# Will this change to a Trainium2 kernel pass its check?

The kernel runs 3 model parts in a row (bertl, mixerl, mpt1b) on the 8 cores of one Trainium2 chip. It is written with Tile and Bass and kept as a source tree under src/, which a build step joins into one file. The check builds it, runs it in the instruction-level simulator with the race detector on, and compares the outputs with a reference. The source before the change passes.

## The change

~~~diff
--- a/src/bertl/attention.py
+++ b/src/bertl/attention.py
@@ -54,7 +54,6 @@
         s.ends(s.pe.last(), *(a[n] for n in ("wq", "wk", "wv", "xT0", "xT1")))
         k.max_banks = (7, 0, 6, 1, 2, 3, 4, 5, 0, 1)
         run(scores.maxima(k, 1, 1, 4))
-        k.stream.open()
         names = [f"x{j}" for j in range(10)] + [f"p{i}" for i in range(4)]
         names += ["ident", "ones", "vecs0", "cols0", "bias", "q0", "q1", "k0", "k1", "v", "bv", "nm", "part", "neg", "ls", "rec"]
         leave(k, names)
--- a/src/common/norms.py
+++ b/src/common/norms.py
@@ -1,4 +1,4 @@
-from src.common.ctx import ALU
+from src.common.ctx import ACT, ALU
 def half_stats(k, ln, h, src, *after):
     s = k.s
     s.dve.wait(*after)
@@ -18,11 +18,15 @@
     return line.mark(line.eng.tensor_scalar(out=out, in0=src, scalar1=mean, scalar2=r, op0=ALU.subtract, op1=ALU.mult))
 def affine16(k, out, t, src, mean, r, gain, bias, m, p):
     s, v = k.s, k.nc.vector
-    s.dve.wait(m)
-    s.dve.wait(s.dve.mark(v.tensor_scalar(out=t[0], in0=src, scalar1=mean, scalar2=None, op0=ALU.subtract)))
-    s.dve.wait(s.dve.mark(v.tensor_tensor(out=t[1], in0=t[0], in1=gain, op=ALU.mult)), p)
+    s.act.wait(m)
+    for n in range(2):
+        c = slice(512 * n, 512 * n + 512)
+        d = s.act.mark(k.nc.scalar.activation(out=t[0][:, c], in_=src[:, c], func=ACT.Identity, scale=-1.0, bias=mean))
+        s.dve.wait(d)
+        g = s.dve.mark(v.tensor_tensor(out=t[1][:, c], in0=t[0][:, c], in1=gain[:, c], op=ALU.mult))
+    s.dve.wait(g, p)
     s.dve.wait(s.dve.mark(v.tensor_scalar(out=t[0], in0=t[1], scalar1=r, scalar2=None, op0=ALU.mult)))
-    return s.dve.mark(v.tensor_tensor(out=out, in0=t[0], in1=bias, op=ALU.add))
+    return s.dve.mark(v.tensor_tensor(out=out, in0=bias, in1=t[0], op=ALU.subtract))
 def affine(k, line, out, t, src, mean, r, gain, bias, m=None, p=None):
     line.wait(m)
     m = line.mark(line.eng.scalar_tensor_tensor(out=t, in0=src, scalar=mean, in1=gain, op0=ALU.subtract, op1=ALU.mult))
--- a/src/common/stream.py
+++ b/src/common/stream.py
@@ -31,13 +31,11 @@
         rows = src[:, c0 : c0 + m].rearrange("(k p) m -> p k m", p=128)
         step = max(1, 1024 // m)
         return [(tensor, tensor[:, i : i + step, :], rows[:, i : i + step, :]) for i in range(0, kt, step)]
-    def _load(self, pieces, ring, gate=0):
+    def _load(self, pieces, ring, gate=False):
         k, sems, counts, done = self.k, self.rings[ring], [0] * ring, {}
         with self._section(done):
             if gate:
-                if gate > self.gates:
-                    self.open()
-                k.nc.sync.wait_ge(self.gate_sem, gate)
+                self._gate()
             for r, (tensor, out, src) in zip(self._next(ring, len(pieces)), pieces):
                 if counts[r]:
                     k.nc.sync.wait_ge(sems[r], counts[r])
@@ -46,18 +44,18 @@
                 done.setdefault((sems[r], counts[r]), []).append(tensor[:])
     def weight(self, tensor, src, c0=0):
         self._load(self._pieces(tensor, src, c0), HEAD)
-    def open(self):
+    def _gate(self):
         self.gates += 1
         self.k.nc.tensor.nop().then_inc(self.gate_sem, 1)
+        self.k.nc.sync.wait_ge(self.gate_sem, self.gates)
     def turn(self):
         with self._section({}):
-            self.open()
-            self.k.nc.sync.wait_ge(self.gate_sem, self.gates)
+            self._gate()
     def later(self, weights, order=(0,) * 4):
         pieces = [iter(self._pieces(*w)) for w in weights]
         self.waiting += [next(pieces[i]) for i in order]
-    def drip(self, n=1, opened=False):
+    def drip(self, n=1):
         if n and self.waiting:
-            self._load(self.waiting[:n], DRIP, self.gates + (not opened))
+            self._load(self.waiting[:n], DRIP, True)
             del self.waiting[:n]
 
--- a/src/schedule.py
+++ b/src/schedule.py
@@ -66,7 +66,6 @@
         k.pid = k.nc.sync.partition_id()
         k.pid_both = k.nc.partition_id([EngineType.SP, EngineType.Activation])
         link.scatter(a["recvA"][:], a["mixA"][:], "R p S t -> S p R t")
-        k.stream.drip(4, opened=True)
         residual.start_a(k)
         outproj.project_a(k)
         group_b(k, lambda k: outproj.flip(k, "A"))
@@ -92,7 +91,7 @@
         units(0, range(4))
         units(1, (0,))
         part(0)
-        units(1, (1,), 4)
+        units(1, (1,), 8)
         units(1, (2, 3))
         outproj.project_b(k)
         part(1)
@@ -102,12 +101,11 @@
         consts.columns(k, "vecs1", "cols1", 6)
         consts.selectors(k)
         residual.keep(k, "B")
-        units(2, (3,))
+        units(2, (3,), 4)
         units(3, (0,))
         part(2)
         part(3)
-        units(3, (1,), 4)
-        units(3, (2, 3))
+        units(3, (1, 2, 3))
         secondnorm.add_kept(k, "A")
         part(4)
         part(5)
@@ -126,7 +124,7 @@
 def third_link(k):
     a = k.a
     outs = (*(f"alln{c}" for c in range(4)), *(f"mrp{j}" for j in range(6)), *(f"rp{j}" for j in range(6, 10)), "palln0", "palln1")
-    with Link(k, "channels", 12, [*(a[n][:] for n in outs), k.every[0][768:1280, :], k.every[1][0:512, :]]) as link:
+    with Link(k, "channels", 11, [*(a[n][:] for n in outs), k.every[1][0:512, :]]) as link:
         behind = link.group(4)
         down(k, "wd", "hidB", 1, "part7", drips=4)
         for j in (6, 7):
@@ -187,12 +185,13 @@
         secondnorm.add_up(k, "B", [6, 7, 8, 9])
         k.stream.drip(2)
         secondnorm.second_norm(k, "B")
-        rows_out(k, link, 0, 6, 10, a["y0B"][:])
 def fourth_link(k):
     a = k.a
     assert not k.stream.waiting
     copies = ((i, j, j + 1) for i, j in (*((1, j) for j in range(4)), *((0, j) for j in range(4, 10)), (1, 4), (1, 5)))
-    with Link(k, "mpt", 15, [a[f"prp{i}"][:] for i in range(8)] + [k.every[1][512:768, :]] + [a[f"all_y2{p}{g}"][:] for p in "acb" for g in range(2)]) as link:
+    outs = [f"prp{i}" for i in range(8)] + [f"all_y2{p}{g}" for p in "acb" for g in range(2)]
+    with Link(k, "mpt", 16, [*(a[n][:] for n in outs), k.every[0][768:1280, :], k.every[1][512:768, :]]) as link:
+        rows_out(k, link, 0, 6, 10, a["y0B"][:])
         halves = [a[f"palln{h}"] for h in range(2)]
         started = [mlp.begin(k, a["pwu00"], halves, m) for m in range(2)]
         for m in range(8):
~~~

## Review

The change alters affine16, the stream gate, the drip places in the schedule, and moves rows_out from the third Link to the fourth. This look asks how stream.py holds its rings, gate semaphore and sections before the change.

~~~text
$ cat -n src/common/stream.py | sed -n '1,70p'
1	HEAD, DRIP = 12, 4
2	class Stream:
3	    def __init__(self, k):
4	        self.k, self.n, self.waiting = k, 0, []
5	        self.rings = {n: [k.tc.alloc_semaphore(f"load{n}_{i}") for i in range(n)] for n in (HEAD, DRIP)}
6	        self.turns = dict.fromkeys(self.rings, 0)
7	        self.soft = k.tc.alloc_semaphore("load_soft")
8	        self.gate_sem, self.gates = k.tc.alloc_semaphore("gate"), 0
9	    def _next(self, ring, n=1):
10	        at = self.turns[ring]
11	        self.turns[ring] += n
12	        return [(at + i) % ring for i in range(n)]
13	    def _section(self, done):
14	        self.n += 1
15	        return self.k.tc.tile_critical(name=f"load{self.n}", done=done)
16	    def load(self, tensor, parts, queue=None):
17	        sem = self.soft if queue is self.k.nc.gpsimd else self.rings[HEAD][self._next(HEAD)[0]]
18	        with self._section({(sem, 16 * len(parts)): [tensor[:]]}):
19	            for out, src in parts:
20	                (queue or self.k.nc.sync).dma_start(out=out, in_=src).then_inc(sem, 16)
21	    def indirect(self, tensors, start):
22	        with self._section({(self.soft, 16): [t[:] for t in tensors]}):
23	            start().then_inc(self.soft, 16)
24	    def rows(self, pairs):
25	        sem = self.rings[HEAD][self._next(HEAD)[0]]
26	        with self._section({(sem, 16 * len(pairs)): [t[:] for t, _ in pairs]}):
27	            for tensor, src in pairs:
28	                self.k.nc.sync.dma_start(out=tensor[0:1, :], in_=src[:].unsqueeze(0)).then_inc(sem, 16)
29	    def _pieces(self, tensor, src, c0=0):
30	        kt, m = tensor.shape[1], tensor.shape[2]
31	        rows = src[:, c0 : c0 + m].rearrange("(k p) m -> p k m", p=128)
32	        step = max(1, 1024 // m)
33	        return [(tensor, tensor[:, i : i + step, :], rows[:, i : i + step, :]) for i in range(0, kt, step)]
34	    def _load(self, pieces, ring, gate=0):
35	        k, sems, counts, done = self.k, self.rings[ring], [0] * ring, {}
36	        with self._section(done):
37	            if gate:
38	                if gate > self.gates:
39	                    self.open()
40	                k.nc.sync.wait_ge(self.gate_sem, gate)
41	            for r, (tensor, out, src) in zip(self._next(ring, len(pieces)), pieces):
42	                if counts[r]:
43	                    k.nc.sync.wait_ge(sems[r], counts[r])
44	                k.nc.sync.dma_start(out=out, in_=src).then_inc(sems[r], 16)
45	                counts[r] += 16
46	                done.setdefault((sems[r], counts[r]), []).append(tensor[:])
47	    def weight(self, tensor, src, c0=0):
48	        self._load(self._pieces(tensor, src, c0), HEAD)
49	    def open(self):
50	        self.gates += 1
51	        self.k.nc.tensor.nop().then_inc(self.gate_sem, 1)
52	    def turn(self):
53	        with self._section({}):
54	            self.open()
55	            self.k.nc.sync.wait_ge(self.gate_sem, self.gates)
56	    def later(self, weights, order=(0,) * 4):
57	        pieces = [iter(self._pieces(*w)) for w in weights]
58	        self.waiting += [next(pieces[i]) for i in order]
59	    def drip(self, n=1, opened=False):
60	        if n and self.waiting:
61	            self._load(self.waiting[:n], DRIP, self.gates + (not opened))
62	            del self.waiting[:n]
~~~

stream.py lines 34 to 62 restart the counts at zero per section, and the change takes a drip of 4 with the gate opened out of schedule.py. This look asks what drips, units and links follow in schedule.py.

~~~text
$ cat -n src/schedule.py | sed -n '80,159p'
80	def second_link(k):
81	    a = k.a
82	    outs = [a[n][:] for n in ("allxB", *(f"rp{j}" for j in range(6)), "ht", "ot")]
83	    with Link(k, "tokens", 8, [*outs, k.every[0][0:768, :]]) as link:
84	        def units(c, ms, drips=0):
85	            for m in ms:
86	                up(k, "wu", f"allxA{c}", f"hidA{c}", m, "bertl", drips)
87	        early = link.group(4)
88	        def part(j):
89	            c, at = layout.chunk(j)
90	            down(k, "wd", f"hidA{c}", at, f"part{j}")
91	            send_part(k, link, f"rp{j}", f"part{j}", early if j < 4 else None)
92	        units(0, range(4))
93	        units(1, (0,))
94	        part(0)
95	        units(1, (1,), 4)
96	        units(1, (2, 3))
97	        outproj.project_b(k)
98	        part(1)
99	        units(2, (0, 1, 2))
100	        outproj.flip_b(k)
101	        link.gather(a["allxB"][:], a["x1TB"][:], "R p k t -> S p R k t")
102	        consts.columns(k, "vecs1", "cols1", 6)
103	        consts.selectors(k)
104	        residual.keep(k, "B")
105	        units(2, (3,))
106	        units(3, (0,))
107	        part(2)
108	        part(3)
109	        units(3, (1,), 4)
110	        units(3, (2, 3))
111	        secondnorm.add_kept(k, "A")
112	        part(4)
113	        part(5)
114	        for tiles in ([0, 1, 2, 3], [4], [5]):
115	            secondnorm.add_up(k, "A", tiles)
116	        secondnorm.second_norm(k, "A")
117	        rows_out(k, link, 0, 0, 3, a["y0A"][0:48])
118	        tokennorm.norm(k)
119	        link.scatter(a["ht"][:], a["h"][:], "R (j q) (S c) -> S (R q) j c", hold=True, S=8, q=16)
120	        rows_out(k, link, 0, 3, 6, a["y0A"][48:96])
121	        for m in range(4):
122	            up(k, "wu", "allxB", "hidB", m, "bertl", drips=4 * (m == 0))
123	        down(k, "wd", "hidB", 0, "part6")
124	        tokenmix.mix(k)
125	        link.scatter(a["ot"][:], a["o2"][:], "R (S q) j c -> S (j q) (R c)", hold=True, S=8, q=16)
126	def third_link(k):
127	    a = k.a
128	    outs = (*(f"alln{c}" for c in range(4)), *(f"mrp{j}" for j in range(6)), *(f"rp{j}" for j in range(6, 10)), "palln0", "palln1")
129	    with Link(k, "channels", 12, [*(a[n][:] for n in outs), k.every[0][768:1280, :], k.every[1][0:512, :]]) as link:
130	        behind = link.group(4)
131	        down(k, "wd", "hidB", 1, "part7", drips=4)
132	        for j in (6, 7):
133	            send_part(k, link, f"rp{j}", f"part{j}", behind)
134	        gain.fold(k, "cwu", "cols1", mixerl.COL["g_c0"], mixerl.COL["b_c0"], mixerl.COL["b_c0up"], 0)
135	        channelnorm.norm(k)
136	        down(k, "wd", "hidB", 2, "part8")
137	        warm(k, 4, 0)
138	        channelnorm.flip(k)
139	        for c in range(4):
140	            link.gather(a[f"alln{c}"][:], a[f"n1T{c}"][:], "R p k t -> S p R k t")
141	        channelnorm.keep(k)
142	        down(k, "wd", "hidB", 3, "part9")
143	        warm(k, 4, 0)
144	        for j in (8, 9):
145	            send_part(k, link, f"rp{j}", f"part{j}", behind)
146	        early = link.group(3)
147	        folds = iter(range(16))
148	        def unit(name, n_folds, drips=0):
149	            if isinstance(name, tuple):
150	                up(k, "cwu", f"alln{name[0]}", f"mhid{name[0]}", name[1], "mixerl", drips)
151	            else:
152	                c, at = layout.chunk(name)
153	                down(k, "cwd", f"mhid{c}", at, f"mpart{name}", drips)
154	                if name < 4:
155	                    send_part(k, link, f"mrp{name}", f"mpart{name}", early if name < 3 else None)
156	            for _ in range(n_folds):
157	                fold.fold(k, next(folds))
158	        for m in range(4):
159	            unit((0, m), 1)
~~~

This look asks what follows from line 160 of schedule.py.

~~~text
$ cat -n src/schedule.py | sed -n '160,238p'
160	        unit((1, 0), 1)
161	        unit(0, 1)
162	        for m in range(1, 4):
163	            unit((1, m), 1, drips=2 * (m % 2))
164	        for m in range(4):
165	            unit((2, m), 1, drips=2 * (m == 1))
166	        for j in range(1, 4):
167	            unit(j, 1)
168	        finish.add_kept(k)
169	        unit((3, 0), 0)
170	        finish.add_first(k)
171	        finish.finish_first(k, lambda *sums: norm.norm(k, *sums))
172	        k.stream.turn()
173	        for j in (0, 2):
174	            store_tiles(k, 0, j, j + 2)
175	        for m in range(1, 4):
176	            unit((3, m), 0)
177	        norm.flip(k)
178	        for h in range(2):
179	            link.gather(a[f"palln{h}"][:], a[f"pnT{h}"][:], "R p k t -> S p R k t")
180	        rows_out(k, link, 1, 0, 4, a["y1"][0:64])
181	        mpt1b_finish.odd_rows(k)
182	        last = link.group(2)
183	        for j in (4, 5):
184	            unit(j, 0)
185	            send_part(k, link, f"mrp{j}", f"mpart{j}", last)
186	        secondnorm.add_kept(k, "B")
187	        secondnorm.add_up(k, "B", [6, 7, 8, 9])
188	        k.stream.drip(2)
189	        secondnorm.second_norm(k, "B")
190	        rows_out(k, link, 0, 6, 10, a["y0B"][:])
191	def fourth_link(k):
192	    a = k.a
193	    assert not k.stream.waiting
194	    copies = ((i, j, j + 1) for i, j in (*((1, j) for j in range(4)), *((0, j) for j in range(4, 10)), (1, 4), (1, 5)))
195	    with Link(k, "mpt", 15, [a[f"prp{i}"][:] for i in range(8)] + [k.every[1][512:768, :]] + [a[f"all_y2{p}{g}"][:] for p in "acb" for g in range(2)]) as link:
196	        halves = [a[f"palln{h}"] for h in range(2)]
197	        started = [mlp.begin(k, a["pwu00"], halves, m) for m in range(2)]
198	        for m in range(8):
199	            mlp.up(k, a[f"pwu{m // 4}0"], halves, a["phid"], m, None, 0, wm=m % 4, begun=started[m] if m < 2 else None, q=mpt1b.Q)
200	            store_tiles(k, *next(copies))
201	            if m == 6:
202	                finish.finish_last(k)
203	                rows_out(k, link, 1, 4, 6, a["y1"][64:96])
204	        for i, (g, n) in enumerate(mpt1b.PIECES):
205	            if i < 4:
206	                store_tiles(k, *next(copies))
207	            mlp.down(k, a[f"pwd{n}"], a["phid"], g, a[f"ppart{i}"])
208	            link.scatter(a[f"prp{i}"][:], a[f"ppart{i}"][:], "R (S x) n -> S (R x) n", S=8)
209	            if i >= mpt1b.LAG:
210	                finish_piece(k, link, i - mpt1b.LAG)
211	        for i in range(len(mpt1b.PIECES) - mpt1b.LAG, len(mpt1b.PIECES)):
212	            finish_piece(k, link, i)
213	def finish_piece(k, link, i):
214	    g, n = mpt1b.PIECES[i]
215	    part, cols = {0: (None, None), 1: ("a", slice(0, 1024)), 2: ("c", slice(1024, 1536)), 3: ("b", slice(1536, 2048))}[n]
216	    if part:
217	        mpt1b_finish.finish(k, g, part)
218	        first, gathered = 16 * mpt1b.PARTS[part][0], k.a[f"all_y2{part}{g}"][:]
219	        src = k.a[f"y2{part}{g}"][first : first + (cols.stop - cols.start) // 8]
220	        link.gather(gathered, src, "R (b x) c -> S (R x) (b c)", x=16)
221	        output.store(k, k.outs[2][128 * g : 128 * g + 128, cols], gathered, act=i in (5, 6))
~~~

This look asks where src names affine16, the gate, open, turn, drip, later and the two moved buffers.

~~~text
$ grep -rnE 'affine16|stream\.(open|turn|drip|later)|gate_sem|rows_out|gather_rows|y0B|k\.every|half_stats|ALU\.divide' src
src/mpt1b/norm.py:7:    marks = [norms.half_stats(k, ln, 0, banks[0], made[0])]
src/mpt1b/norm.py:8:    marks.append(norms.half_stats(k, ln, 1, banks[1], copy(1, made[1])))
src/mpt1b/finish.py:7:    rows = k.every[1][0:512, :].rearrange("(g s x two) (b c) -> g s two b x c", g=2, s=8, two=2, b=8)
src/mpt1b/loads.py:6:    k.stream.later([_up(k, 0, 0)])
src/mpt1b/loads.py:7:    k.stream.later([_up(k, 1, i) for i in range(2)], (0, 1) * 4)
src/mpt1b/loads.py:9:    k.stream.later([(k.a[f"pwd{i}"], k.ins["mpt1b_w_down"], 512 * i) for i in range(4)], (1, 1, 1, 1, 2, 2, 2, 2, 0, 3, 0, 3, 0, 0, 3, 3))
src/bertl/secondnorm.py:32:        marks = [norms.half_stats(k, ln, n, x[:, n, :]) for n in range(2)]
src/bertl/plan.py:13:    "y0B": (86016, (64, 1024), BF, 4, 5),
src/bertl/outproj.py:31:        marks.append(norms.half_stats(k, a[f"ln{i}"], n, x[n], m))
src/bertl/attention.py:57:        k.stream.open()
src/schedule.py:27:    k.every = output.buffers(k)
src/schedule.py:49:    k.stream.drip(drips)
src/schedule.py:52:    k.stream.drip(drips)
src/schedule.py:55:def rows_out(k, link, i, first, last, src):
src/schedule.py:56:    output.gather_rows(link, k.every[i][128 * first : 128 * last, :], src)
src/schedule.py:58:    out, src = (t[128 * first : 128 * last, :].rearrange("(a e) c -> e a c", e=16) for t in (k.outs[i], k.every[i]))
src/schedule.py:69:        k.stream.drip(4, opened=True)
src/schedule.py:83:    with Link(k, "tokens", 8, [*outs, k.every[0][0:768, :]]) as link:
src/schedule.py:117:        rows_out(k, link, 0, 0, 3, a["y0A"][0:48])
src/schedule.py:120:        rows_out(k, link, 0, 3, 6, a["y0A"][48:96])
src/schedule.py:129:    with Link(k, "channels", 12, [*(a[n][:] for n in outs), k.every[0][768:1280, :], k.every[1][0:512, :]]) as link:
src/schedule.py:172:        k.stream.turn()
src/schedule.py:180:        rows_out(k, link, 1, 0, 4, a["y1"][0:64])
src/schedule.py:188:        k.stream.drip(2)
src/schedule.py:190:        rows_out(k, link, 0, 6, 10, a["y0B"][:])
src/schedule.py:195:    with Link(k, "mpt", 15, [a[f"prp{i}"][:] for i in range(8)] + [k.every[1][512:768, :]] + [a[f"all_y2{p}{g}"][:] for p in "acb" for g in range(2)]) as link:
src/schedule.py:203:                rows_out(k, link, 1, 4, 6, a["y1"][64:96])
src/common/output.py:5:def gather_rows(link, dst, src):
src/common/stream.py:8:        self.gate_sem, self.gates = k.tc.alloc_semaphore("gate"), 0
src/common/stream.py:40:                k.nc.sync.wait_ge(self.gate_sem, gate)
src/common/stream.py:51:        self.k.nc.tensor.nop().then_inc(self.gate_sem, 1)
src/common/stream.py:55:            self.k.nc.sync.wait_ge(self.gate_sem, self.gates)
src/common/norms.py:2:def half_stats(k, ln, h, src, *after):
src/common/norms.py:19:def affine16(k, out, t, src, mean, r, gain, bias, m, p):
src/mixerl/channelnorm.py:18:        marks = [norms.half_stats(k, ln, 0, pair[:96, 0, :], full[2])]
src/mixerl/channelnorm.py:19:        marks.append(norms.half_stats(k, ln, 1, pair[:96, 1, :], keep(1, full[3])))
src/mixerl/tokennorm.py:9:        marks = [norms.half_stats(k, ln, n, x[:, n * 512 : (n + 1) * 512]) for n in range(2)]
src/mixerl/tokennorm.py:11:        m = norms.affine16(k, a["h"][:], (t[:, :1024], t[:, 1024:]), x[:], mean, r, a["r_gt"][:], a["r_bt"][:], m, p)
~~~

The lists show affine16 called at tokennorm.py line 11, open at attention.py line 57, and y0B placed at bertl/plan.py line 13. Hazards named: H1 bias and output in affine16, H2 release of its tiles, H3 gate counts, H4 drip order against slot owners, H5 lifetime of y0B and every[0] rows, H6 Link count 16. What does tokennorm.py end and mark?

~~~text
$ cat -n src/mixerl/tokennorm.py | sed -n '1,13p'
1	from src.common import norms
2	from src.common.ctx import BF
3	from src.common.section import Section
4	from src.mixerl.config import EPS
5	def norm(k):
6	    a = k.a
7	    x, ln, t = a["y0A"], a["ln4"], a["t"][:96].bitcast(BF)
8	    with Section(k, "token_norm") as s:
9	        marks = [norms.half_stats(k, ln, n, x[:, n * 512 : (n + 1) * 512]) for n in range(2)]
10	        mean, r, m, p = norms.moments(k, ln, 96, EPS, *marks)
11	        m = norms.affine16(k, a["h"][:], (t[:, :1024], t[:, 1024:]), x[:], mean, r, a["r_gt"][:], a["r_bt"][:], m, p)
12	        s.makes(m, a["h"])
13	        s.ends(m, x, ln, a["t"], a["r_gt"], a["r_bt"])
~~~

tokennorm.py ends y0A, ln4, t and both rows at the mark that affine16 returns. How does section.py wait, mark and end?

~~~text
$ cat -n src/common/section.py | sed -n '1,59p'
1	class Line:
2	    def __init__(self, section, eng, sem):
3	        self.section, self.eng, self.sem, self.n, self.seen = section, eng, sem, 0, {}
4	    def mark(self, inst):
5	        inst.then_inc(self.sem, 1)
6	        self.n += 1
7	        return self, self.n
8	    def wait(self, *marks):
9	        for m in marks:
10	            if isinstance(m, list):
11	                self.wait(*m)
12	            elif m is not None and m[0].section is self.section and self.seen.get(m[0], 0) < m[1]:
13	                self.eng.wait_ge(m[0].sem, m[1])
14	                self.seen[m[0]] = m[1]
15	    def last(self):
16	        return (self, self.n) if self.n else None
17	class Sems:
18	    def __init__(self, tc):
19	        names = ("pe", "act", "dve", "pool")
20	        self.sets = [{n: tc.alloc_semaphore(f"{n}_{i}") for n in names} for i in range(3)]
21	        self.turn = 0
22	    def take(self):
23	        self.turn += 1
24	        return self.sets[self.turn % len(self.sets)]
25	class Section:
26	    def __init__(self, k, name):
27	        self.k, self.name = k, name
28	    def __enter__(self):
29	        nc, sems = self.k.nc, self.k.sems.take()
30	        self.pe = Line(self, nc.tensor, sems["pe"])
31	        self.act = Line(self, nc.scalar, sems["act"])
32	        self.dve = Line(self, nc.vector, sems["dve"])
33	        self.pool = Line(self, nc.gpsimd, sems["pool"])
34	        self.done, self.sole, self.rest = {}, set(), []
35	        self.k.s = self
36	        self.guard = self.k.tc.tile_critical(name=self.name, done=self.done)
37	        self.guard.__enter__()
38	        return self
39	    def ends(self, mark, *tensors):
40	        if mark[0].section is self:
41	            self.rest.append((mark, tensors))
42	    def makes(self, mark, *tensors):
43	        self.sole.add((mark[0], mark[1]))
44	        self._list(mark, tensors)
45	    def _list(self, mark, tensors):
46	        self.done.setdefault((mark[0].sem, mark[1]), []).extend(t[:] for t in tensors)
47	    def __exit__(self, *exc):
48	        if exc[0] is None:
49	            for (line, n), tensors in self.rest:
50	                if (line, n) in self.sole:
51	                    if (line, line.n) in self.sole:
52	                        line.wait(line.last())
53	                        line.mark(line.eng.nop())
54	                    n = line.n
55	                self._list((line, n), tensors)
56	            for line in (self.pe, self.act, self.dve, self.pool):
57	                if line.n:
58	                    self.done.setdefault((line.sem, line.n), [])
59	        return self.guard.__exit__(*exc)
~~~

schedule.py lines 83, 129 and 195 pass counts to Link, and the change turns 12 into 11 and 15 into 16. Hazards H5 and H6 hang on it. How does exchange.py use the count and the output list?

~~~text
$ cat -n src/common/exchange.py | sed -n '1,35p'
1	from src.common import layout
2	class Link:
3	    def __init__(self, k, name, sends, outs):
4	        self.k, self.name, self.n = k, name, 0
5	        self.guard = k.tc.collective(replica_groups=layout.GROUPS, shared_outs=outs, sems=sends)
6	    def __enter__(self):
7	        self.cc = self.guard.__enter__()
8	        self.k.link = self
9	        return self
10	    def __exit__(self, *exc):
11	        assert exc[0] or self.n == len(self.cc.sems), (self.name, self.n)
12	        return self.guard.__exit__(*exc)
13	    def group(self, n):
14	        self.n += 1
15	        return Group(self.cc.sems[self.n - 1], n)
16	    def _send(self, out, in_, hold, group, **word):
17	        group = group or self.group(1)
18	        inc = self.cc.remote_dma_broadcast_einops(out, in_, remote_sem=group.sem, **word)
19	        if group.add(inc, [out]) and hold is not None:
20	            self.cc.wait_inc(group.sem, group.total, acquire=group.outs, block_collective=hold)
21	        return group
22	    def landed(self, group):
23	        self.cc.wait_inc(group.sem, group.total, acquire=group.outs, block_collective=True)
24	    def scatter(self, out, in_, pattern, hold=False, group=None, **sizes):
25	        return self._send(out, in_, hold, group, rearrange=pattern, sizes=sizes or None)
26	    def gather(self, out, in_, pattern, hold=False, group=None, **sizes):
27	        return self._send(out, in_, hold, group, repeat=pattern, sizes=sizes or None)
28	class Group:
29	    def __init__(self, sem, n):
30	        self.sem, self.left, self.total, self.outs = sem, n, 0, []
31	    def add(self, inc, outs):
32	        self.left -= 1
33	        self.total += inc
34	        self.outs += outs
35	        return self.left == 0
~~~

bertl/plan.py line 13 places y0B at 86016 with two more numbers, 4 and 5, perhaps its phases; hazard H5 hangs on them. Which tiles of the bertl plan share its bytes?

~~~text
$ cat -n src/bertl/plan.py | sed -n '1,58p'
1	from src.common.ctx import BF, F32
2	from src.common.layout import CHUNKS
3	PLAN = {
4	    "part": (4384, (128, 10, 2, 2), F32, 0, 1),
5	    "bv": (4544, (128, 128), BF, 0, 0),
6	    "neg": (4800, (128, 10, 2), F32, 0, 0),
7	    "wo": (34816, (128, 8, 1024), BF, 0, 2),
8	    "hidB": (38912, (128, 4, 4, 128), BF, 3, 3),
9	    "wu": (51200, (128, 8, 512), BF, 0, 3),
10	    "wd": (59392, (128, 4, 1024), BF, 0, 3),
11	    "recvA": (86016, (128, 8, 96), BF, 0, 1),
12	    "recvB": (87552, (128, 8, 64), BF, 0, 2),
13	    "y0B": (86016, (64, 1024), BF, 4, 5),
14	    "allxB": (100864, (128, 8, 8, 64), BF, 0, 3),
15	    "xT0": (129536, (128, 8, 640), BF, 0, 0),
16	    "xT1": (139776, (128, 8, 640), BF, 0, 0),
17	    "s": (133632, (128, 1024), F32, 1, 3),
18	    "t": (137728, (128, 1024), F32, 1, 3),
19	    "s2": (141824, (128, 1024), F32, 1, 4),
20	    "t2": (170496, (128, 1024), F32, 2, 4),
21	    "wq": (150016, (128, 8, 128), BF, 0, 0),
22	    "wk": (152064, (128, 8, 128), BF, 0, 0),
23	    "wv": (154112, (128, 8, 128), BF, 0, 0),
24	    "q0": (156160, (128, 1280), BF, 0, 1),
25	    "q1": (158720, (128, 1280), BF, 0, 1),
26	    "k0": (161280, (128, 1280), BF, 0, 1),
27	    "k1": (163840, (128, 1280), BF, 0, 1),
28	    "v": (168960, (128, 10, 256), BF, 0, 1),
29	    "nm": (174080, (128, 10, 128), BF, 0, 1),
30	    "mixA": (176640, (128, 8, 96), BF, 0, 1),
31	    "mixB": (178176, (128, 8, 64), BF, 0, 1),
32	    "xbB": (187904, (64, 1024), F32, 0, 2),
33	    "xoA": (202240, (96, 1024), BF, 0, 1),
34	    "xoB": (204288, (64, 1024), BF, 0, 1),
35	    "nrmB": (192000, (64, 1024), BF, 1, 2),
36	    "nrmA": (196096, (96, 1024), BF, 1, 2),
37	    "r_bab": (198144, (96, 1024), F32, 0, 2),
38	    "x1TB": (202240, (128, 8, 64), BF, 2, 2),
39	    "y0A": (209408, (96, 1024), BF, 2, 4),
40	}
41	for _i, _n in enumerate(("bo", "ga", "ba", "gm", "bm", "bd")):
42	    PLAN["r_" + _n] = (67584 + 2048 * _i, (96, 1024), BF, 0, 4 if _n in ("gm", "bm") else 2)
43	for _i, (_a, _b) in enumerate(CHUNKS):
44	    PLAN[f"x1TA{_i}"] = (206336 + 256 * _a, (128, 8, 16 * (_b - _a)), BF, 1, 1)
45	    PLAN[f"allxA{_i}"] = (88576 + 2048 * _a, (128, 8, 8, 16 * (_b - _a)), BF, 0, 2)
46	    PLAN[f"hidA{_i}"] = (203264 + 1024 * _a, (128, 4, _b - _a, 128), BF, 2, 2)
47	for _i in range(4):
48	    PLAN[f"p{_i}"] = (109056 + 2048 * _i, (128, 2, 512), BF, 1, 1)
49	PLAN["ls"] = (117248, (128, 512), F32, 1, 1)
50	PLAN["rec"] = (119296, (128, 512), F32, 1, 1)
51	for _j in range(10):
52	    PLAN[f"x{_j}"] = (109056 + 2048 * _j, (128, 1024), BF, 0, 0)
53	for _j in range(6):
54	    PLAN[f"part{_j}"] = (109056 + 2048 * _j, (128, 1024), BF, 2, 3)
55	    PLAN[f"rp{_j}"] = (121344 + 2048 * _j, (128, 1024), BF, 1, 3)
56	for _j in range(4):
57	    PLAN[f"part{6 + _j}"] = (43008 + 2048 * _j, (128, 1024), BF, 3, 4)
58	    PLAN[f"rp{6 + _j}"] = (100864 + 2048 * _j, (128, 1024), BF, 4, 4)
~~~

The grep named mpt1b/loads.py lines 6, 7 and 9 as the calls of later. For H4, which pieces stand in the waiting list and in which order?

~~~text
$ cat -n src/mpt1b/loads.py | sed -n '1,9p'
1	def _up(k, h, i):
2	    return k.a[f"pwu{h}{i}"], k.ins["mpt1b_w_up"][1024 * i : 1024 * i + 1024, :], 512 * h
3	def early(k):
4	    k.stream.weight(*_up(k, 0, 1))
5	def up(k):
6	    k.stream.later([_up(k, 0, 0)])
7	    k.stream.later([_up(k, 1, i) for i in range(2)], (0, 1) * 4)
8	def down(k):
9	    k.stream.later([(k.a[f"pwd{i}"], k.ins["mpt1b_w_down"], 512 * i) for i in range(4)], (1, 1, 1, 1, 2, 2, 2, 2, 0, 3, 0, 3, 0, 0, 3, 3))
~~~

section.py line 36 and exchange.py line 5 rely on tile_critical and collective. For H2 and H3, which pages in docs explain the release of tiles and the semaphore of the section?

~~~text
$ grep -rnE 'tile_critical|collective|shared_outs|block_collective' docs
(library or docs, not printed)
~~~

docs/SKILL.md line 168 pointed to programming-models/02-tile.md; docs/SKILL.md lies beside trainium-docs. For H3 and H4, which lines in docs/trainium-docs speak of done=, of tc.collective's sems and shared outputs?

~~~text
$ grep -rnE 'done=|tc\.collective\(|shared_outs|wait_inc|block_collective' docs/trainium-docs/programming-models
(library or docs, not printed)
~~~

The docs grep pointed to docs/trainium-docs/programming-models/02-tile.md lines 118 to 160, where values count from the section's entry. For H3 and H4, what must done list and cover?

~~~text
$ cat -n docs/trainium-docs/programming-models/02-tile.md | sed -n '136,164p'
(library or docs, not printed)
~~~

02-tile.md lines 147 to 162 count from entry, which fits the eight-piece drip (H4). H1 to H5 come out safe on the read lines, and the counts of H6 come to 11 and 16. Does the check of the changed kernel agree?

## Verdict

1. The change moves the first of the four steps of affine16, the subtraction of the mean, to the scalar engine, drops the early gate, regroups drips, and moves the y0B gather to the fourth Link.
2. H1, values: activation gives mean minus x, and bias minus the product restores the sign. Each half waits for its own act mark; the last vector steps wait for g and p.
3. H2, release: the scalar read of y0A precedes the final vector mark that tokennorm.py line 13 ends; section.py lines 56 to 58 list the act count.
4. H3, gate: each gated section now makes one nop increment and waits for that total, as stream.py turn did.
5. H4, drips: 8+4+4+4+4+2+2 = 28 equals the 4+8+16 pieces. The eight-piece drip waits 16 before reusing each semaphore; 02-tile.md lines 147 and 157 count from entry. The pwu10 and pwu11 tiles were already claimed at schedule.py line 95.
6. H5: y0B keeps its bytes through phase 5 by bertl/plan.py line 13, sharing them with recvA and recvB, which end by phase 2. every[0] rows land before their stores, since _send traces wait_inc at once.
7. H6: the third Link counts 1+4+1+1+2+1+1 = 11, the fourth 1+1+8+6 = 16.

Forecast: passes.

## The check

~~~text
tile_stack_bertl_mixerl_mpt1b.py: 41 modules, 1514 lines
Relative error of output 0 in the simulator: 3.329e-03
Relative error of output 1 in the simulator: 5.073e-03
Relative error of output 2 in the simulator: 5.772e-03
1 passed
~~~

## What the pass rests on

The check answered that the changed kernel passes, with 1 passed and relative errors up to 5.772e-03. The wait for d in affine16 is a new cross-engine order. How do the lines around it now stand in norms.py?

~~~text
$ cat -n src/common/norms.py | sed -n '19,30p'
19	def affine16(k, out, t, src, mean, r, gain, bias, m, p):
20	    s, v = k.s, k.nc.vector
21	    s.act.wait(m)
22	    for n in range(2):
23	        c = slice(512 * n, 512 * n + 512)
24	        d = s.act.mark(k.nc.scalar.activation(out=t[0][:, c], in_=src[:, c], func=ACT.Identity, scale=-1.0, bias=mean))
25	        s.dve.wait(d)
26	        g = s.dve.mark(v.tensor_tensor(out=t[1][:, c], in0=t[0][:, c], in1=gain[:, c], op=ALU.mult))
27	    s.dve.wait(g, p)
28	    s.dve.wait(s.dve.mark(v.tensor_scalar(out=t[0], in0=t[1], scalar1=r, scalar2=None, op0=ALU.mult)))
29	    return s.dve.mark(v.tensor_tensor(out=out, in0=bias, in1=t[0], op=ALU.subtract))
30	def affine(k, line, out, t, src, mean, r, gain, bias, m=None, p=None):
~~~

If the wait for d goes, d stays assigned and unread, so a lint in the build could refuse the patch first. Does build.py look for unused names or other style faults?

~~~text
$ grep -rnE 'unused|never|raise|assert|exit' src/build.py
53:                sys.exit(f"{path_of(name)}:{n.lineno}: import src modules at the top of the file, by full path")
59:                            sys.exit(f"{path_of(name)}:{n.lineno}: write 'import {a.name} as x'")
74:            sys.exit(f"{at}: {self.name} has no name {name}")
87:            assert isinstance(n.ctx, ast.Load) and n.lineno == n.end_lineno, f"{at}: not supported"
161:            sys.exit(f"no such module: {name}")
~~~

The bytes of t decide whether a read check could fire ahead of a race report. Which lines of src/bertl name the tile t or s as keys?

~~~text
$ grep -rnE '"t"|"s"|\[tn\]|\[sn\]|ROWS|ROWS =' src/bertl
src/bertl/secondnorm.py:1:from src.bertl.config import EPS, GROUPS, ROWS, SUMS
src/bertl/secondnorm.py:14:        s.ends(s.pe.mark(mm), a.pairs[SUMS], a["ident"], a[ROWS[g][1]])
src/bertl/secondnorm.py:29:    sn, _, i, _ = ROWS[g]
src/bertl/secondnorm.py:30:    x, t, ln, y0 = a.pairs[SUMS][:rows], a[sn][:rows], a[f"ln{2 + i}"], a["y0" + g]
src/bertl/secondnorm.py:41:        s.ends(m, ln, a[sn], y0, a["r_gm"], a["r_bm"])
src/bertl/config.py:7:ROWS = {"A": ("s", "t", 0, 3), "B": ("s2", "t2", 1, 2)}
src/bertl/plan.py:17:    "s": (133632, (128, 1024), F32, 1, 3),
src/bertl/plan.py:18:    "t": (137728, (128, 1024), F32, 1, 3),
src/bertl/outproj.py:1:from src.bertl.config import EPS, GROUPS, ROWS
src/bertl/outproj.py:10:    rows, pair, marks = GROUPS[g][1], ROWS[g][3], []
src/bertl/outproj.py:22:    sn, _, i, pair = ROWS[g]
src/bertl/outproj.py:29:            m = s.dve.mark(nc.vector.tensor_tensor(out=a[sn][:rows, c], in0=x[n], in1=a["xbB"][:, c], op=ALU.add))
src/bertl/outproj.py:30:            x[n] = a[sn][:rows, c]
src/bertl/outproj.py:36:    s.ends(last, a["nrm" + g], a[f"ln{i}"], *([a["xbB"], a[sn]] if g == "B" else []))
src/bertl/outproj.py:39:    rows, pair = GROUPS[g][1], ROWS[g][3]
src/bertl/loads.py:3:ROWS = (("bo", "b_o"), ("ba", "b_a"), ("bd", "b_down"), ("ga", "g_a"), ("gm", "g_m"), ("bm", "b_m"))
src/bertl/loads.py:28:    stream.rows([(a["r_" + n], ins["bertl_" + src]) for n, src in ROWS])
src/bertl/residual.py:1:from src.bertl.config import GROUPS, ROWS
src/bertl/residual.py:11:    rows, (_, _, _, pair) = GROUPS["A"][1], ROWS["A"]
src/bertl/residual.py:22:    both = k.a[ROWS[g][1]][: GROUPS[g][1]].bitcast(BF)
src/bertl/residual.py:27:    sn, tn, i, _ = ROWS[g]
src/bertl/residual.py:29:    x, t = a[sn][:rows], a[tn][:rows]
src/bertl/residual.py:39:        s.ends(m, a[sn], a[tn], a["nrmA"] if g == "A" else a[f"ln{i}"], a["r_ga"], a["r_bab"])
~~~

The lines show norms.py line 25 as the wait between the activation and the multiplication, build.py printed no check for unused names, and residual.py lines 22 to 39 use t earlier. Does the race detector report the read of t when this wait is removed?

Line 25 of norms.py is the wait in affine16 that orders the vector multiplication of each half behind the scalar activation that wrote t[0]. Both instructions stand in one section body, and before the change both steps ran on the vector engine. Without it the multiplication on line 26 reads t[0] while the activation on line 24 may still write it, and the later vector write of t[0] on line 28 is unordered too. The race detector should report this as a data race.

~~~diff
--- a/src/common/norms.py
+++ b/src/common/norms.py
@@ -22,7 +22,6 @@
     for n in range(2):
         c = slice(512 * n, 512 * n + 512)
         d = s.act.mark(k.nc.scalar.activation(out=t[0][:, c], in_=src[:, c], func=ACT.Identity, scale=-1.0, bias=mean))
-        s.dve.wait(d)
         g = s.dve.mark(v.tensor_tensor(out=t[1][:, c], in0=t[0][:, c], in1=gain[:, c], op=ALU.mult))
     s.dve.wait(g, p)
     s.dve.wait(s.dve.mark(v.tensor_scalar(out=t[0], in0=t[1], scalar1=r, scalar2=None, op0=ALU.mult)))
~~~

The build should pass and the simulator should stop with a RaceCondition in the token_norm section, between the activation on line 24 of norms.py and a vector instruction that accesses the same half of t.

~~~text
tile_stack_bertl_mixerl_mpt1b.py: 41 modules, 1513 lines
E   concourse.bass_interp.WorkerRaceCondition: Worker process crashed during simulation: 1 (exit code 1), 2 (exit code 1), 3 (exit code 1), 4 (exit code 1), 5 (exit code 1), 6 (exit code 1), 7 (exit code 1), 8 (exit code 1)
E   Worker 1 raised bass_rust.RaceCondition: Single-core race (core 0)
E   WRITE(timed_kernel/t_1282) without proper synchronization with prior op READ(timed_kernel/t_1282) which is DVE instruction #118, but this WRITE is only synchronized with DVE instructions through #117.
E   Prior Instruction I-1847 : DVE TensorTensor wait:S[pool_2]>=10 out=[dt.bfloat16@timed_kernel/t_1282_set+1024:[[2048, 96], [1, 512]]] in=[dt.bfloat16@timed_kernel/t_1282_set:[[2048, 96], [1, 512]], dt.bfloat16@timed_kernel/r_gt_250_set:[[1024, 96], [1, 512]]] op=AluOpType.mult  update:S[dve_0]++1 layer=timed_kernel
E   Current Instruction I-1846 : ACT Activation wait:S[act_0]>=67 out=[dt.bfloat16@timed_kernel/t_1282_set:[[2048, 96], [1, 512]]] in=[dt.bfloat16@timed_kernel/y0A_1810_set:[[1024, 96], [1, 512]], dt.float32@timed_kernel/ln4_1832_set+12:[[24, 96], [1, 1]], -1, 0] func=ActivationFunctionType.Identity  update:S[act_0]++1 layer=timed_kernel
E   Prior READ AP: PhysicalAccessPattern(ap=[[2048, 96], [1, 512]], offset=0, dtype=dt.bfloat16, dynamic_ap_info=None, memref='timed_kernel/t_1282', memsetref='timed_kernel/t_1282_set', shape_register=None, bass_ap=None)
E   Current WRITE AP: PhysicalAccessPattern(ap=[[2048, 96], [1, 512]], offset=0, dtype=dt.bfloat16, dynamic_ap_info=None, memref='timed_kernel/t_1282', memsetref='timed_kernel/t_1282_set', shape_register=None, bass_ap=None)
E   Shadow view of prior READ:1011
E   Shadow view of current WRITE:1011
E   Prior Instruction Traceback:
E     File "test_sim_stack_bertl_mixerl_mpt1b.py", line 1161, in test_tile_stack_bertl_mixerl_mpt1b
E       _rtest()
E     File "test_sim_stack_bertl_mixerl_mpt1b.py", line 867, in test_tile_stack_bertl_mixerl_mpt1b
E       _ret = tile_stack_bertl_mixerl_mpt1b_kernel(tc, ins, outs)
E     File "src/main.py:6, in tile_stack_bertl_mixerl_mpt1b_kernel
E       schedule__run(tc, ins, outs)
E     File "src/schedule.py:43, in schedule__run
E       schedule__second_link(k)
E     File "src/schedule.py:116, in schedule__second_link
E       mixerl_tokennorm__norm(k)
E     File "src/mixerl/tokennorm.py:11, in mixerl_tokennorm__norm
E       m = common_norms__affine16(k, a["h"][:], (t[:, :1024], t[:, 1024:]), x[:], mean, r, a["r_gt"][:], a["r_bt"][:], m, p)
E     File "src/common/norms.py:25, in common_norms__affine16
E       g = s.dve.mark(v.tensor_tensor(out=t[1][:, c], in0=t[0][:, c], in1=gain[:, c], op=common_ctx__ALU.mult))
E   Current Instruction Traceback:
E     File "test_sim_stack_bertl_mixerl_mpt1b.py", line 1161, in test_tile_stack_bertl_mixerl_mpt1b
E       _rtest()
E     File "test_sim_stack_bertl_mixerl_mpt1b.py", line 867, in test_tile_stack_bertl_mixerl_mpt1b
E       _ret = tile_stack_bertl_mixerl_mpt1b_kernel(tc, ins, outs)
E     File "src/main.py:6, in tile_stack_bertl_mixerl_mpt1b_kernel
E       schedule__run(tc, ins, outs)
E     File "src/schedule.py:43, in schedule__run
E       schedule__second_link(k)
E     File "src/schedule.py:116, in schedule__second_link
E       mixerl_tokennorm__norm(k)
E     File "src/mixerl/tokennorm.py:11, in mixerl_tokennorm__norm
E       m = common_norms__affine16(k, a["h"][:], (t[:, :1024], t[:, 1024:]), x[:], mean, r, a["r_gt"][:], a["r_bt"][:], m, p)
E     File "src/common/norms.py:24, in common_norms__affine16
E       d = s.act.mark(k.nc.scalar.activation(out=t[0][:, c], in_=src[:, c], func=common_ctx__ACT.Identity, scale=-1.0, bias=mean))
E   caused by RuntimeError: in instruction I-1846: OpDebugInfo(OpDebugInfoData { op_name: None, tensorizer_id: None, filename: Some("tile_stack_bertl_mixerl_mpt1b.py"), lineno: Some(263), bass_funcname: Some("common_norms__affine16"), kernel_name: Some("test_tile_stack_bertl_mixerl_mpt1b:timed_kernel"), 
E   (The other workers' errors are in this exception's `raised`, and on stderr.)
1 failed
~~~

## Why

In affine16 of src/common/norms.py, the change lets a scalar activation write each half of t[0], which the vector multiplication by gain then reads. s.dve.wait(d) on line 25 puts that multiplication behind the activation's mark. The changed kernel passed. With this one line removed, worker 1 raised RaceCondition on core 0: the activation's write of tile t was not synchronized with the multiplication's read, DVE instruction #118. That run bears out this wait alone; no run isolates the dropped early gate, the regrouped drips, the y0B gather in the fourth Link or its count of 16.

In the source before the change and in the changed version, the multiplication by gain waited for the mark of the instruction that wrote the part of t[0] it reads, and both passed; without that wait the run failed.

Read before the verdict: src/common/stream.py:1-70, src/schedule.py:80-159, src/schedule.py:160-238, src/mixerl/tokennorm.py:1-13, src/common/section.py:1-59, src/common/exchange.py:1-35, src/bertl/plan.py:1-58, src/mpt1b/loads.py:1-9, docs/trainium-docs/programming-models/02-tile.md:136-164.
